# Will this change to a Trainium2 kernel pass its check?

The kernel runs 3 model parts in a row (tinyllama, hgrn, minicpm2) on the 8 cores of one Trainium2 chip. It is written with Tile and Bass and kept as a source tree under src/, which a build step joins into one file. The check builds it, runs it in the instruction-level simulator with the race detector on, and compares the outputs with a reference. The source before the change passes.

## The change

~~~diff
--- a/src/common/arena.py
+++ b/src/common/arena.py
@@ -9,9 +9,15 @@
     "parts": 12288,
     "work": 16512,
 }
-class Bank:
-    def __init__(self, tensor):
-        self.tensor, self.f, self.h = tensor, tensor[:], tensor[:].bitcast(BF16)
+class Placed:
+    def __init__(self, arena, tensor):
+        self.arena, self.tensor, self.name, self.shape = arena, tensor, tensor.name, tensor.shape
+    def __getitem__(self, key):
+        self.arena.touched[self.name] = self
+        return self.tensor[key]
+class Bank(Placed):
+    f = property(lambda self: self[:])
+    h = property(lambda self: self[:].bitcast(BF16))
 class Ring:
     def __init__(self, banks):
         self.left = [(b, ()) for b in banks]
@@ -21,7 +27,7 @@
         self.left.append((bank, marks))
 class Arena:
     def __init__(self, nc, stack):
-        self.nc, self.placed, self.retired = nc, [], {}
+        self.nc, self.touched, self.retired = nc, {}, {}
         pad = -nc.sbuf_base % 32
         base = nc.sbuf_base + pad
         self.slab = stack.enter_context(nc.sbuf_tensor("arena", [128, pad + sum(AREAS.values())], U8))
@@ -29,7 +35,7 @@
         for name, size in AREAS.items():
             self.start[name], self.end[name], self.used[name] = base, base + size, base
             base += size
-        self.banks = [Bank(stack.enter_context(nc.psum_tensor(f"bank{i}", [128, 512], F32))) for i in range(8)]
+        self.banks = [Bank(self, stack.enter_context(nc.psum_tensor(f"bank{i}", [128, 512], F32))) for i in range(8)]
         self.small, self.wide = Ring(self.banks[0:2]), Ring(self.banks[2:8])
     def tile(self, area, name, shape, dtype=BF16, at=None):
         size = (4 if dtype == F32 else 2) * _product(shape[1:])
@@ -37,9 +43,7 @@
         assert offset + size <= self.end[area], f"{name}: {size} bytes at {offset - self.start[area]} of area {area}"
         if at is None:
             self.used[area] = -(-(offset + size) // 32) * 32
-        t = self.nc.alloc_sbuf_tensor_at(name, list(shape), dtype, offset=offset)
-        self.placed.append(t)
-        return t
+        return Placed(self, self.nc.alloc_sbuf_tensor_at(name, list(shape), dtype, offset=offset))
     def retire(self, tensors, marks):
         for t in tensors:
             self.retired[t.name] = [m for m in marks if m]
--- a/src/common/context.py
+++ b/src/common/context.py
@@ -1,4 +1,4 @@
-from contextlib import ExitStack
+from contextlib import ExitStack, contextmanager
 from src.common.arena import Arena
 from src.common.exchange import Exchange
 from src.common.order import Holds, Progress
@@ -7,8 +7,8 @@
         self.tc, self.nc, self.ins, self.outs = tc, tc.nc, ins, outs
         self.stack = ExitStack()
         self.arena = Arena(tc.nc, self.stack)
-        self.hold = Holds()
-        self.pe, self.act, self.dve, self.pool = (Progress(tc, n) for n in ("pe", "act", "dve", "pool"))
+        self.section, self.hold = None, Holds(self)
+        self.pe, self.act, self.dve, self.pool = self.counters = [Progress(self, n) for n in ("pe", "act", "dve", "pool")]
         self.exchange = Exchange(self)
         self.pids = {}
         self.stream = self.consts = self.squared = None
@@ -17,7 +17,18 @@
             self.pids[engine.engine] = engine.partition_id()
         return self.pids[engine.engine]
     def progress(self):
-        return [c.now() for c in (self.pe, self.act, self.dve, self.pool)]
+        return [c.now() for c in self.counters]
+    @contextmanager
+    def critical(self, name):
+        self.section, self.arena.touched, done = name, {}, {}
+        for c in self.counters:
+            c.count = 0
+        with self.tc.tile_critical(name=name, done=done):
+            yield
+            for x in self.arena.touched.values():
+                for m in self.arena.retired.get(x.name, self.progress()):
+                    if m and m.section in (None, name):
+                        done.setdefault((m.sem, m.value), []).append(x.tensor[:])
     def hold_pool(self, *marks):
         self.hold(self.nc.gpsimd, self.pool.now(), *marks)
     def inputs(self, layer):
--- a/src/common/order.py
+++ b/src/common/order.py
@@ -1,23 +1,25 @@
 from collections import namedtuple
-Mark = namedtuple("Mark", "sem value")
+Mark = namedtuple("Mark", "sem value section", defaults=(None,))
 class Progress:
-    def __init__(self, tc, name):
-        self.sem, self.count = tc.alloc_semaphore(name), 0
+    def __init__(self, cx, name):
+        self.cx, self.sem, self.count = cx, cx.tc.alloc_semaphore(name), 0
     def tick(self, inst):
         inst.then_inc(self.sem, 1)
         self.count += 1
-        return Mark(self.sem, self.count)
+        return self.now()
     def now(self):
-        return Mark(self.sem, self.count) if self.count else None
+        return Mark(self.sem, self.count, self.cx.section) if self.count else None
 class Holds:
-    def __init__(self):
-        self.passed = {}
+    def __init__(self, cx):
+        self.cx, self.passed = cx, {}
     def __call__(self, engine, *marks):
         for m in marks:
-            if m is None or self.passed.get((engine.engine, m.sem.name), 0) >= m.value:
+            if m is None or m.section not in (None, self.cx.section):
                 continue
-            engine.wait_ge(m.sem, m.value)
-            self.passed[engine.engine, m.sem.name] = m.value
+            key = engine.engine, m.sem.name, m.section
+            if self.passed.get(key, 0) < m.value:
+                engine.wait_ge(m.sem, m.value)
+                self.passed[key] = m.value
 def run(*stages):
     for s in stages:
         for _ in s:
--- a/src/schedule.py
+++ b/src/schedule.py
@@ -1,6 +1,4 @@
-from collections import defaultdict
 from types import SimpleNamespace
-from concourse.mybir import EngineType
 from src.common.consts import Consts
 from src.common.context import Context
 from src.common.order import pause, run, step, weave
@@ -15,11 +13,17 @@
     cx = Context(tc, ins, outs)
     with cx.stack:
         t, h, m = states(cx)
-        done = {}
-        with tc.tile_critical(name="layers", done=done):
-            body(cx, t, h, m)
-            finished(cx, done, h, m)
-        stores(cx, h, m)
+        with cx.critical("prompt"):
+            prompt(cx, t, h, m)
+        with cx.critical("recurrence"):
+            recurrence(cx, t, h, m)
+        store_y0(cx, h)
+        with cx.critical("decode_attention"):
+            decode_attention(cx, h, m)
+        store_y1(cx, h)
+        with cx.critical("decode_feed_forward"):
+            decode_feed_forward(cx, m)
+        cx.nc.sync.dma_start(out=outs[2][:, :], in_=m.p.y2all[:].rearrange("p c n -> p (c n)"))
 def states(cx):
     t, h, m = SimpleNamespace(), SimpleNamespace(), SimpleNamespace()
     ti, hi, mi = cx.inputs("tinyllama"), cx.inputs("hgrn"), cx.inputs("minicpm2")
@@ -43,7 +47,7 @@
     h.y0all, h.y0T, h.y0, h.trailed, h.done, h.gate_free = t.y0all, t.y0T, t.y0, [None, None], [None, None], [None, None]
     m.keys = {}
     return t, h, m
-def body(cx, t, h, m):
+def prompt(cx, t, h, m):
     three = range(3)
     t.vectors.clear()
     cx.stream.advance()
@@ -55,12 +59,12 @@
     for i in three:
         t_entry.entry(cx, t, i)
     t_weights.shape_rotary(cx, t.p)
-    projects, attends, outputs, x1s, ins, outs, y0s = ([f(cx, t, i) for i in three] for f in (t_project.project, t_attend.attend, t_output.output, t_output.finish, t_in.ffn_in, t_out.ffn_out, t_out.finish))
     t.own.load()
     t_weights.own_columns(cx, t.p)
     t.vectors.load(t.vectors.cleared)
     h_weights.bias(cx, h.p)
     m_weights.rotary(cx, m.p)
+    projects, attends, outputs, x1s, ins, outs, t.ends = ([f(cx, t, i) for i in three] for f in (t_project.project, t_attend.attend, t_output.output, t_output.finish, t_in.ffn_in, t_out.ffn_out, t_out.finish))
     warm(cx, 8, t.p.hT[0][:, 0:4, :].rearrange("p k t -> p (k t)"), *t.hT[0])
     step(*projects[:2])
     run(projects[0])
@@ -84,44 +88,46 @@
     m_weights.shape_rotary(cx, m.p)
     run(ins[2])
     run(outs[0], outs[1])
-    step(y0s[0])
-    weave(outs[2], y0s[0])
-    step(y0s[1])
-    h.glu_done = t.glu_done
-    h.trail_free = [t.down[2]]
+    step(t.ends[0])
+    weave(outs[2], t.ends[0])
+    run(t.ends[1])
+    for i in three[:2]:
+        cx.arena.retire([h.p.y0all[i]], [h.y0all[i]])
+def recurrence(cx, t, h, m):
+    three = range(3)
+    h.glu_done, h.trail_free = t.glu_done, [t.down[2]]
     h_gates.join_columns(cx, h)
-    gates, h_x1s, h_ins = ([f(cx, h, i) for i in three] for f in (h_gates.gates, h_output.finish, h_in.ffn_in))
+    gates, x1s, ins = ([f(cx, h, i) for i in three] for f in (h_gates.gates, h_output.finish, h_in.ffn_in))
     part = cx.exchange.ends("part")
-    weave(gates[0], y0s[1])
-    step(y0s[2])
-    weave(gates[1], y0s[2])
-    h.msg_free = cx.exchange.ends("y0")
-    h.flow_free = [t.y0[2]]
+    run(gates[0])
+    step(t.ends[2])
+    weave(gates[1], t.ends[2])
+    h.msg_free, h.flow_free = cx.exchange.ends("y0"), [t.y0[2]]
     run(h_output.output(cx, h, 0, 0, *part))
     run(h_output.output(cx, h, 1, 1, *part))
     run(gates[2])
-    step(h_x1s[0])
-    weave(h_output.output(cx, h, 2, 0, *cx.exchange.ends("s0")), h_x1s[0])
-    step(h_x1s[1])
-    weave(h_ins[0], h_x1s[1])
-    step(h_x1s[2])
-    weave(h_out.ffn_out(cx, h, 0, 1, *cx.exchange.ends("s1")), h_x1s[2])
-    run(h_ins[1])
+    step(x1s[0])
+    weave(h_output.output(cx, h, 2, 0, *cx.exchange.ends("s0")), x1s[0])
+    step(x1s[1])
+    weave(ins[0], x1s[1])
+    step(x1s[2])
+    weave(h_out.ffn_out(cx, h, 0, 1, *cx.exchange.ends("s1")), x1s[2])
+    run(ins[1])
     run(h_out.ffn_out(cx, h, 1, 0, *cx.exchange.ends("s2")))
     h_out.finish(cx, h, 0)
-    run(h_ins[2])
+    run(ins[2])
     h_out.send_rows(cx, h, 0)
-    cx.arena.retire([*t.p.mixed, *t.p.x1all, t.p.wide_junk, *h.p.y0T, *h.p.x1all], cx.progress())
     run(h_out.ffn_out(cx, h, 2, 1, *cx.exchange.ends("half0")))
-    m.hidden_free = cx.pe.now()
-    cx.stream.free("wd2", m.hidden_free)
+    cx.stream.free("wd2", cx.pe.now())
+    for x, mark in ((h.p.y0all[2], h.y0all[2]), (h.p.y1all[0], h.y1all[0])):
+        cx.arena.retire([x], [mark])
+def decode_attention(cx, h, m):
     keys = m_cache.turn_keys(cx, m)
     for _ in range(5):
         step(keys)
     h_out.finish(cx, h, 1)
     h_out.finish(cx, h, 2)
-    m.y1 = h.y1[2]
-    m.early_free = [h.x1[2]]
+    m.y1, m.early_free, m.hidden_free = h.y1[2], [h.x1[2]], cx.pe.now()
     m_entry.entry(cx, m)
     m.seen["x"] = m.xall
     m_project.clear_queries(cx, m)
@@ -131,24 +137,21 @@
     m_project.project(cx, m)
     m_scores.scores(cx, m)
     m_values.values(cx, m)
+    for i in (1, 2):
+        cx.arena.retire([h.p.y1all[i]], [h.y1all[i]])
+def decode_feed_forward(cx, m):
     m_output.output(cx, m)
     m_ffn.ffn_in(cx, m)
     m_ffn.ffn_out(cx, m)
     cx.exchange.finish()
-def finished(cx, done, h, m):
-    for x, mark in [(h.p.y0all[i], h.y0all[i]) for i in range(3)] + [(h.p.y1all[i], h.y1all[i]) for i in range(3)] + [(m.p.y2all, m.y2all)]:
-        cx.arena.retire([x], [mark])
-    for x in [*cx.arena.placed, *(b.tensor for b in cx.arena.banks)]:
-        for mark in cx.arena.retired.get(x.name, cx.progress()):
-            done.setdefault((mark.sem, mark.value), []).append(x[:])
-def stores(cx, h, m):
-    nc, outs = cx.nc, cx.outs
-    with cx.tc.manual_schedule(engines={EngineType.SP}):
-        for i in range(3):
-            y0 = outs[0][128 * i : 128 * i + 128, :]
-            nc.sync.dma_start(out=y0[:, 0:NEXT_D].rearrange("t (c n) -> t c n", c=8), in_=h.p.y0all[i][:, :, 0:NEXT])
-            nc.sync.dma_start(out=y0[:, NEXT_D:].rearrange("t (c n) -> t c n", c=8), in_=h.p.y0all[i][:, :, NEXT:])
-        for i in range(3):
-            nc.sync.dma_start(out=outs[1][128 * i : 128 * i + 128, :], in_=h.p.y1all[i][:].rearrange("p c n -> p (c n)"))
-        nc.sync.dma_start(out=outs[2][:, :], in_=m.p.y2all[:].rearrange("p c n -> p (c n)"))
+    cx.arena.retire([m.p.y2all], [m.y2all])
+def store_y0(cx, h):
+    nc, out = cx.nc, cx.outs[0]
+    for i in range(3):
+        rows = out[128 * i : 128 * i + 128, :]
+        nc.sync.dma_start(out=rows[:, 0:NEXT_D].rearrange("t (c n) -> t c n", c=8), in_=h.p.y0all[i][:, :, 0:NEXT])
+        nc.sync.dma_start(out=rows[:, NEXT_D:].rearrange("t (c n) -> t c n", c=8), in_=h.p.y0all[i][:, :, NEXT:])
+def store_y1(cx, h):
+    for i in range(3):
+        cx.nc.sync.dma_start(out=cx.outs[1][128 * i : 128 * i + 128, :], in_=h.p.y1all[i][:].rearrange("p c n -> p (c n)"))
 
~~~

## Review

The diff splits one tile_critical into four and sets each counter's count to 0 at the start of each section, while the semaphores pe, act, dve and pool are still allocated once. This look follows the name tile_critical in the diff: where in the library do tile_critical and alloc_semaphore stand?

~~~text
$ grep -rnE 'tile_critical|alloc_semaphore|sem_clear|clear_sem' lib/concourse
(library or docs, not printed)
~~~

The listing points to lib/concourse/tile_rust.pyi, where alloc_semaphore stands at 734, tile_critical at 849 and a boundary helper at 1127. This look reads the declaration of tile_critical from 849: which semaphores does a section reset, and what do readers wait for?

~~~text
$ cat -n lib/concourse/tile_rust.pyi | sed -n '845,924p'
(library or docs, not printed)
~~~

The stub at 849 gives the parameters sync_engine, no_gpsimd_drain and done, but says nothing of which semaphores a section resets or what readers wait for. The behaviour may be described in prose; this look, from the same name tile_critical, asks: what do the docs say of done, of semaphores kept between sections, and of the entry and exit of a section?

~~~text
$ grep -rnE 'tile_critical|critical section|done=' docs
(library or docs, not printed)
~~~

The docs grep showed that the values listed in done are relative to the entry of their section, so that several sections may use one semaphore, and pointed to docs/trainium-docs/programming-models/02-tile.md lines 118 to 160. This look reads that passage: what conditions does done place on accesses, left-out tensors, counts from other sections and waits inside the body?

~~~text
$ cat -n docs/trainium-docs/programming-models/02-tile.md | sed -n '116,168p'
(library or docs, not printed)
~~~

Lines 147 to 168 answer: values count from entry, a left-out hand-placed tensor keeps drains, and a listed semaphore's largest value must equal its section's increments. Hazards opened: marks of an old section compared with new counts; touched tensors whose retirement mark is foreign; section-less marks listed cumulatively; holds skipped for memory Tile cannot see. Which places in src/ wait, make marks or retire?

~~~text
$ grep -rnE 'retire\(|Mark\(|wait_ge|\.value|\.count\b|alloc_semaphore|wait_critical|Progress\(|bank\.tensor|\.placed|\.passed|then_inc|sem_clear|semaphore\(' src
src/minicpm2/weights.py:23:    sem = cx.tc.alloc_semaphore("minicpm2_rotary")
src/minicpm2/weights.py:25:        nc.gpsimd.dma_start(out=p.cs[:, j, :], in_=ins[n].rearrange("o e -> (o e)").partition_broadcast(N)).then_inc(sem, 16)
src/minicpm2/weights.py:26:    p.cs_in = Mark(sem, 32)
src/minicpm2/scores.py:14:        cx.hold(nc.tensor, *free, s.operands, *s.keys.values())
src/schedule.py:114:    cx.arena.retire([*t.p.mixed, *t.p.x1all, t.p.wide_junk, *h.p.y0T, *h.p.x1all], cx.progress())
src/schedule.py:133:    m_values.values(cx, m)
src/schedule.py:140:        cx.arena.retire([x], [mark])
src/schedule.py:141:    for x in [*cx.arena.placed, *(b.tensor for b in cx.arena.banks)]:
src/schedule.py:143:            done.setdefault((mark.sem, mark.value), []).append(x[:])
src/common/arena.py:24:        self.nc, self.placed, self.retired = nc, [], {}
src/common/arena.py:27:        self.slab = stack.enter_context(nc.sbuf_tensor("arena", [128, pad + sum(AREAS.values())], U8))
src/common/arena.py:41:        self.placed.append(t)
src/common/arena.py:43:    def retire(self, tensors, marks):
src/common/stream.py:22:        self.sems = [cx.tc.alloc_semaphore(f"stream{k}") for k in range(self.SEMS)]
src/common/stream.py:55:                cx.hold(nc.sync, Mark(self.sems[k], self.counts[k]))
src/common/stream.py:60:                nc.sync.dma_start(out=part(x.tile), in_=source).then_inc(self.sems[k], 16)
src/common/stream.py:62:            x.mark = Mark(self.sems[k], self.counts[k])
src/common/order.py:5:        self.sem, self.count = tc.alloc_semaphore(name), 0
src/common/order.py:7:        inst.then_inc(self.sem, 1)
src/common/order.py:8:        self.count += 1
src/common/order.py:9:        return Mark(self.sem, self.count)
src/common/order.py:11:        return Mark(self.sem, self.count) if self.count else None
src/common/order.py:14:        self.passed = {}
src/common/order.py:17:            if m is None or self.passed.get((engine.engine, m.sem.name), 0) >= m.value:
src/common/order.py:19:            engine.wait_ge(m.sem, m.value)
src/common/order.py:20:            self.passed[engine.engine, m.sem.name] = m.value
src/common/consts.py:14:        nc, sem = self.cx.nc, self.cx.tc.alloc_semaphore(dst.name.split("/")[-1] + "_in")
src/common/consts.py:16:        nc.scalar.dma_start(out=dst[:], in_=src[:, :]).then_inc(sem, 16)
src/common/consts.py:17:        return Mark(sem, 16)
src/common/vectors.py:12:        sem = self.cx.tc.alloc_semaphore(self.name + "_in")
src/common/vectors.py:17:            self.engine.dma_start(out=dst, in_=src if isinstance(rows, slice) else src.unsqueeze(0)).then_inc(sem, 16)
src/common/vectors.py:18:        self.mark = Mark(sem, 16 * len(self.pieces))
src/common/exchange.py:13:        arrived, done = (cx.tc.alloc_semaphore(f"{name}_{end}") for end in ("in", "out"))
src/common/exchange.py:16:        end = Mark(done, pool.remote_dma_broadcast_local_sem_inc)
src/common/exchange.py:18:        return Mark(arrived, self.ARRIVALS)
src/common/context.py:11:        self.pe, self.act, self.dve, self.pool = (Progress(tc, n) for n in ("pe", "act", "dve", "pool"))
src/tinyllama/weights.py:38:    pool, sem = cx.nc.gpsimd, cx.tc.alloc_semaphore("xown_in")
src/tinyllama/weights.py:40:    pool.dma_start(out=p.xown[:, :, 0:NEXT], in_=x[:, :, bass.ds(pid * NEXT, NEXT)]).then_inc(sem, 16)
src/tinyllama/weights.py:41:    pool.dma_start(out=p.xown[:, :, NEXT:OWN], in_=x[:, :, bass.ds(pid * REST + NEXT_D, REST)]).then_inc(sem, 16)
src/tinyllama/weights.py:42:    p.xown_in = Mark(sem, 32)
(51 lines in all)
~~~

The first 40 of 51 lines showed section-less marks for stream, constants, vectors and exchange, counters ticked only in order.py among those printed, and retire calls at schedule.py 114 and 140; 11 lines stayed unprinted. From the diff's Placed and touched: which tiles are placed on explicit bytes, and who aliases y0all and y1all?

~~~text
$ grep -rnE 'at=|\.tile\(|\.offset|y0all|y1all|address_of|\.end\[|\.start\[' src
src/minicpm2/plan.py:10:    p.xall = [tile("entry", f"xall3_{i}", [128, 8, 50], at=9216 + 800 * i) for i in range(2)]
src/minicpm2/plan.py:11:    p.mixall = tile("entry", "mixall3", [64, 8, ROWS], at=10816)
src/minicpm2/plan.py:12:    p.hall = tile("parts", "hall3", [120, 8, 4 * N], at=0)
src/minicpm2/plan.py:13:    p.y2all = tile("parts", "y2all", [N, 8, OWN], at=1536)
src/schedule.py:39:    for s, names in ((t, "r hT projected turned v qkT p_read pT_read attended mixT mixed x1 x1_turned hid parts down y0 y0all"), (h, "s x1 x1_turned hid y1 y1all")):
src/schedule.py:43:    h.y0all, h.y0T, h.y0, h.trailed, h.done, h.gate_free = t.y0all, t.y0T, t.y0, [None, None], [None, None], [None, None]
src/schedule.py:139:    for x, mark in [(h.p.y0all[i], h.y0all[i]) for i in range(3)] + [(h.p.y1all[i], h.y1all[i]) for i in range(3)] + [(m.p.y2all, m.y2all)]:
src/schedule.py:149:            nc.sync.dma_start(out=y0[:, 0:NEXT_D].rearrange("t (c n) -> t c n", c=8), in_=h.p.y0all[i][:, :, 0:NEXT])
src/schedule.py:150:            nc.sync.dma_start(out=y0[:, NEXT_D:].rearrange("t (c n) -> t c n", c=8), in_=h.p.y0all[i][:, :, NEXT:])
src/schedule.py:152:            nc.sync.dma_start(out=outs[1][128 * i : 128 * i + 128, :], in_=h.p.y1all[i][:].rearrange("p c n -> p (c n)"))
src/common/arena.py:30:            self.start[name], self.end[name], self.used[name] = base, base + size, base
src/common/arena.py:34:    def tile(self, area, name, shape, dtype=BF16, at=None):
src/common/arena.py:36:        offset = self.used[area] if at is None else self.start[area] + at
src/common/arena.py:37:        assert offset + size <= self.end[area], f"{name}: {size} bytes at {offset - self.start[area]} of area {area}"
src/common/arena.py:46:    def reuse(self, area, at=0):
src/common/arena.py:47:        self.used[area] = self.start[area] + at
src/common/stream.py:24:        size = cx.arena.end["ring"] - cx.arena.start["ring"]
src/common/stream.py:37:            x.tile = cx.arena.tile("ring", x.name, x.shape, at=lo)
src/common/vectors.py:7:        self.stage = cx.arena.tile("const", name + "_rows", [self.rows, 128 * step])
src/common/vectors.py:8:        self.cols = cx.arena.tile("const", name + "_cols", [128, len(names)], F32)
src/common/exchange.py:8:        return self._send(name, every, mine, after, repeat="R p f -> S p R f")
src/common/exchange.py:21:        every = cx.arena.tile("const", "hello", [128, 8, 1], F32)
src/tinyllama/ffn_out.py:27:    s.y0all[i] = cx.exchange.gather(f"y0r{i}", s.next.y0all[i][:], y[:])
src/tinyllama/plan.py:30:    p.wide_junk = tile("entry", "wide_junk", [128, 2048], at=0)
src/tinyllama/plan.py:32:    p.stage.append(tile("work", "stage2", [128, 8, 256], at=8192))
src/hgrn/ffn_out.py:16:    s.y1all[i] = cx.exchange.gather(f"y1r{i}", s.p.y1all[i][:], s.p.y1[i][:], s.y1[i])
src/hgrn/plan.py:8:    p.y0T = [tile("entry", f"y0T{i}", [128, 8, 258], at=4128 * i) for i in three]
src/hgrn/plan.py:9:    p.y0all = [tile("mix", f"y0all{i}", [128, 8, 256], at=4096 * i) for i in three]
src/hgrn/plan.py:10:    p.mixed = [tile("parts", f"mixed2_{i}", [128, 8, 192], at=4096 * i) for i in three]
src/hgrn/plan.py:11:    p.x1all = [tile("entry", f"x1all2_{i}", [128, 8, 258], at=4128 * i) for i in three]
src/hgrn/plan.py:12:    p.parts = [tile("parts", f"parts2_{i}", [128, 8, 192], at=4096 * i) for i in three]
src/hgrn/plan.py:13:    p.y1all = [tile("entry", f"y1all{i}", [128, 8, 192], at=3072 * i) for i in three]
src/hgrn/plan.py:14:    p.gate = tile("work", "gate_a", [128, 3, 128], F32, at=8192), tile("work", "gate_b", [64, 3, 128], F32, at=9728)
src/hgrn/plan.py:15:    p.soft = tile("work", "soft_a", [128, 3, 128], F32, at=11264), tile("work", "soft_b", [64, 3, 128], F32, at=12800)
src/hgrn/plan.py:16:    p.hid = [tile("work", f"hid2_{i}", [128, 512], at=at) for i, at in enumerate((6144, 7168, 14336))]
src/hgrn/plan.py:17:    p.stage = [tile("work", f"stage_h{i}", [128, 8, 192], at=3072 * i) for i in range(2)]
~~~

The listing showed aliases in area entry, where y1all shares bytes with y0T, x1all2 and wide_junk, and that y0all and y1all are filled by exchange.gather, so their retirement marks are arrival marks without a section. From the diff's h_out.finish and ffn_out: who permits peers to write y1all once retire of x1all has gone, and which marks cross into decode_attention?

~~~text
$ cat -n src/hgrn/ffn_out.py | sed -n '1,60p'
1	from src.common.reduce import add_parts, groups_of, send_partial
2	from src.common.types import ALU
3	from src.hgrn.config import BLOCKS, OWN, T
4	def ffn_out(cx, s, i, slot, *free):
5	    p = s.p
6	    w, here = cx.stream.get("wd2")
7	    hid = [p.hid[i][:, T * k : T * k + T] for k in range(BLOCKS)]
8	    s.parts[i] = yield from send_partial(cx, f"half{i}", p.stage[slot], p.parts[i], groups_of(OWN), hid, [w[:, k, :] for k in range(BLOCKS)], here, s.hid[i], *free)
9	def finish(cx, s, i):
10	    nc, p = cx.nc, s.p
11	    bank, m = add_parts(cx, p.parts[i], slice(0, T), s.parts[i])
12	    cx.hold(nc.vector, m, s.x1[i])
13	    s.y1[i] = cx.dve.tick(nc.vector.tensor_tensor(p.y1[i][:], bank.f[:, 0:OWN], p.x1[:, i, :], ALU.add))
14	    cx.arena.wide.give(bank, s.y1[i])
15	def send_rows(cx, s, i):
16	    s.y1all[i] = cx.exchange.gather(f"y1r{i}", s.p.y1all[i][:], s.p.y1[i][:], s.y1[i])
~~~

The listings above name src/common/exchange.py: its gather fills y0all and y1all, and its lines 16 and 18 make marks without a section. This look asks: which marks does a send hold before it starts, how are the arrival and completion semaphores chosen, and which tiles are passed to the remote transfer?

~~~text
$ cat -n src/common/exchange.py | sed -n '1,50p'
1	from src.common.order import Mark
2	from src.common.types import F32, I32
3	class Exchange:
4	    ARRIVALS = 16
5	    def __init__(self, cx):
6	        self.cx, self.sent = cx, []
7	    def gather(self, name, every, mine, *after):
8	        return self._send(name, every, mine, after, repeat="R p f -> S p R f")
9	    def scatter(self, name, every, mine, *after):
10	        return self._send(name, every, mine, after, rearrange="R p (S f) -> S p R f")
11	    def _send(self, name, every, mine, after, **pattern):
12	        cx, pool = self.cx, self.cx.nc.gpsimd
13	        arrived, done = (cx.tc.alloc_semaphore(f"{name}_{end}") for end in ("in", "out"))
14	        cx.hold(pool, *after)
15	        pool.remote_dma_broadcast_einops(every.bitcast(I32), mine.bitcast(I32), remote_sem=arrived, local_sem=done, **pattern)
16	        end = Mark(done, pool.remote_dma_broadcast_local_sem_inc)
17	        self.sent.append((name, end))
18	        return Mark(arrived, self.ARRIVALS)
19	    def open(self):
20	        cx, t = self.cx, self.cx.consts.minus_half
21	        every = cx.arena.tile("const", "hello", [128, 8, 1], F32)
22	        self.opened = self.gather("hello", every[:], t[:], cx.consts.half_ready)
23	    def ends(self, *kinds):
24	        return [end for name, end in self.sent if name.startswith(kinds)]
25	    def finish(self):
26	        self.cx.hold(self.cx.nc.gpsimd, self.opened, *self.ends(""))
~~~

hgrn/ffn_out.py 9-16 and exchange.py 11-18 show that a send holds its own after marks, that y1all arrival marks have no section, and that finish holds s.x1[i], for i = 1 and 2 a mark of the earlier section; permission from peers comes through partial messages, still to be weighed. From schedule.py in the diff: do any ticks occur in states, before a section opens?

~~~text
$ cat -n src/schedule.py | sed -n '14,93p'
14	def build(tc, ins, outs):
15	    cx = Context(tc, ins, outs)
16	    with cx.stack:
17	        t, h, m = states(cx)
18	        done = {}
19	        with tc.tile_critical(name="layers", done=done):
20	            body(cx, t, h, m)
21	            finished(cx, done, h, m)
22	        stores(cx, h, m)
23	def states(cx):
24	    t, h, m = SimpleNamespace(), SimpleNamespace(), SimpleNamespace()
25	    ti, hi, mi = cx.inputs("tinyllama"), cx.inputs("hgrn"), cx.inputs("minicpm2")
26	    cx.consts = Consts(cx)
27	    names, pieces = own_rows(h_weights.vectors(hi) + m_weights.vectors(mi))
28	    t.vectors = h.vectors = m.vectors = Vectors(cx, "late", names, pieces, cx.nc.gpsimd)
29	    t.own = Vectors(cx, "own_g", ["g", "g+"], t_weights.own_pieces(cx, ti), cx.nc.gpsimd)
30	    t.gains = Vectors(cx, "gains", range(16), t_weights.gain_pieces(ti), cx.nc.scalar, step=4)
31	    gate = lambda d, i: Gate(lambda: d.get(i))
32	    tl, hl, ml = t_weights.loads(cx, ti), h_weights.loads(hi), m_weights.loads(mi)
33	    t.x1all, t.y0T, h.mixed, h.x1all, h.parts, m.seen = {}, {}, {}, {}, {}, {}
34	    rotary = lambda: t_weights.rotary(cx, t.p)
35	    cx.stream = Stream(cx, [*tl[:6], rotary, *tl[6:-1], gate(t.x1all, 1), tl[-1], *hl[:-1], gate(h.mixed, 1), hl[-1], gate(h.x1all, 2), *ml[:3], gate(m.seen, "x"), *ml[3:]])
36	    t.p = t_plan.plan(cx)
37	    h.p = h_plan.plan(cx, t.p)
38	    m.p = m_plan.plan(cx, h.p)
39	    for s, names in ((t, "r hT projected turned v qkT p_read pT_read attended mixT mixed x1 x1_turned hid parts down y0 y0all"), (h, "s x1 x1_turned hid y1 y1all")):
40	        for n in names.split():
41	            setattr(s, n, {})
42	    t.glu_done, t.next = None, h.p
43	    h.y0all, h.y0T, h.y0, h.trailed, h.done, h.gate_free = t.y0all, t.y0T, t.y0, [None, None], [None, None], [None, None]
44	    m.keys = {}
45	    return t, h, m
46	def body(cx, t, h, m):
47	    three = range(3)
48	    t.vectors.clear()
49	    cx.stream.advance()
50	    cx.consts.identity()
51	    t.gains.load()
52	    cx.consts.masks()
53	    cx.exchange.open()
54	    t.gains.turn()
55	    for i in three:
56	        t_entry.entry(cx, t, i)
57	    t_weights.shape_rotary(cx, t.p)
58	    projects, attends, outputs, x1s, ins, outs, y0s = ([f(cx, t, i) for i in three] for f in (t_project.project, t_attend.attend, t_output.output, t_output.finish, t_in.ffn_in, t_out.ffn_out, t_out.finish))
59	    t.own.load()
60	    t_weights.own_columns(cx, t.p)
61	    t.vectors.load(t.vectors.cleared)
62	    h_weights.bias(cx, h.p)
63	    m_weights.rotary(cx, m.p)
64	    warm(cx, 8, t.p.hT[0][:, 0:4, :].rearrange("p k t -> p (k t)"), *t.hT[0])
65	    step(*projects[:2])
66	    run(projects[0])
67	    step(projects[2])
68	    run(projects[1])
69	    weave(attends[0], projects[2])
70	    step(attends[1], attends[1])
71	    run(outputs[0], attends[1])
72	    t.vectors.turn()
73	    t.own.turn()
74	    step(attends[2], attends[2])
75	    run(outputs[1])
76	    step(x1s[0])
77	    weave(attends[2], x1s[0])
78	    run(outputs[2])
79	    step(x1s[1])
80	    t_in.join_columns(cx, t)
81	    weave(ins[0], x1s[1], pause(5), x1s[2])
82	    run(ins[1])
83	    h_weights.forget_bias(cx, h)
84	    m_weights.shape_rotary(cx, m.p)
85	    run(ins[2])
86	    run(outs[0], outs[1])
87	    step(y0s[0])
88	    weave(outs[2], y0s[0])
89	    step(y0s[1])
90	    h.glu_done = t.glu_done
91	    h.trail_free = [t.down[2]]
92	    h_gates.join_columns(cx, h)
93	    gates, h_x1s, h_ins = ([f(cx, h, i) for i in three] for f in (h_gates.gates, h_output.finish, h_in.ffn_in))
~~~

Lines 14-45 of schedule.py show no tick inside states itself, though constructors called there stay unread; lines 47-93 show the body up to the first hgrn generators. The diff's now() gives None while a section's count is 0, and its Holds compares marks by section. Which other code uses now(), progress(), hold_pool or ranks marks by value, and which marks does it hand to remote sends?

~~~text
$ grep -rnE '\.now\(|progress\(|hold_pool|hold\(nc\.gpsimd|hold\(pool|max\(|sorted\(|\.free\(|exchange\.(gather|scatter|ends)|getattr\(' src
src/minicpm2/output.py:11:    cx.stream.free("wo3", m)
src/minicpm2/output.py:18:    s.x1all = cx.exchange.gather("x13", p.xall[1][:], p.xm[1][:], end, stat)
src/minicpm2/values.py:28:    cx.stream.free("v3", m)
src/minicpm2/values.py:34:    s.mixall = cx.exchange.gather("mix3", p.mixall[:], p.mix[:].rearrange("p g i c -> p (g i c)"), end)
src/minicpm2/project.py:18:    cx.stream.free("wqkv3", m)
src/minicpm2/project.py:34:    cx.hold_pool(s.hidden_free)
src/minicpm2/ffn.py:19:    cx.stream.free("wgu3", m)
src/minicpm2/ffn.py:28:    s.hall = cx.exchange.gather("hid3", p.hall[:], p.hT[:], end)
src/minicpm2/ffn.py:34:    cx.stream.free("wd3", m)
src/minicpm2/ffn.py:38:    s.y2all = cx.exchange.gather("y2", p.y2all[:], p.y2[:], end)
src/minicpm2/scores.py:25:    cx.stream.free("k3", m)
src/minicpm2/entry.py:14:        cx.hold_pool(*s.early_free)
src/minicpm2/entry.py:24:    s.xall = cx.exchange.gather("x3", p.xall[0][:], p.xm[0][:], end, stat)
src/schedule.py:94:    part = cx.exchange.ends("part")
src/schedule.py:98:    h.msg_free = cx.exchange.ends("y0")
src/schedule.py:104:    weave(h_output.output(cx, h, 2, 0, *cx.exchange.ends("s0")), h_x1s[0])
src/schedule.py:108:    weave(h_out.ffn_out(cx, h, 0, 1, *cx.exchange.ends("s1")), h_x1s[2])
src/schedule.py:110:    run(h_out.ffn_out(cx, h, 1, 0, *cx.exchange.ends("s2")))
src/schedule.py:114:    cx.arena.retire([*t.p.mixed, *t.p.x1all, t.p.wide_junk, *h.p.y0T, *h.p.x1all], cx.progress())
src/schedule.py:115:    run(h_out.ffn_out(cx, h, 2, 1, *cx.exchange.ends("half0")))
src/schedule.py:116:    m.hidden_free = cx.pe.now()
src/schedule.py:117:    cx.stream.free("wd2", m.hidden_free)
src/schedule.py:142:        for mark in cx.arena.retired.get(x.name, cx.progress()):
src/common/norm.py:10:    cx.hold_pool(m, cx.consts.ready)
src/common/reduce.py:26:    return cx.exchange.scatter(name, every[:], stage[:].rearrange("p c n -> p (c n)"), *ends)
src/common/stream.py:35:            left = [(a, min(b, lo), y) for a, b, y in live if a < lo] + [(max(a, hi), b, y) for a, b, y in live if b > hi]
src/common/exchange.py:14:        cx.hold(pool, *after)
src/common/context.py:19:    def progress(self):
src/common/context.py:20:        return [c.now() for c in (self.pe, self.act, self.dve, self.pool)]
src/common/context.py:21:    def hold_pool(self, *marks):
src/common/context.py:22:        self.hold(self.nc.gpsimd, self.pool.now(), *marks)
src/tinyllama/ffn_out.py:12:    s.parts[i] = yield from send_partial(cx, f"part{i}", p.stage[slot], p.parts[i], groups_of(NEXT, REST), hid, rows, here, s.hid[i], s.attended[2], *cx.exchange.ends("mix"))
src/tinyllama/ffn_out.py:13:    s.down[i] = cx.pe.now()
src/tinyllama/ffn_out.py:15:        cx.stream.free("wd", s.down[i])
src/tinyllama/ffn_out.py:26:    s.y0T[i] = cx.exchange.gather(f"y0t{i}", s.next.y0T[i][:], p.y0m[i][:], out, stat)
src/tinyllama/ffn_out.py:27:    s.y0all[i] = cx.exchange.gather(f"y0r{i}", s.next.y0all[i][:], y[:])
src/tinyllama/output.py:10:    s.mixed[i] = yield from send_partial(cx, f"mix{i}", p.stage[i % 2], p.mixed[i], groups_of(NEXT, REST), lhs, [w[:, k, :] for k in range(2)], here, s.mixT[i], *cx.exchange.ends(f"mix{i - 2}"))
src/tinyllama/output.py:12:        cx.stream.free("wo", cx.pe.now())
src/tinyllama/output.py:23:    s.x1_turned[i] = cx.pe.now()
src/tinyllama/output.py:25:    s.x1all[i] = cx.exchange.gather(f"x1{i}", p.x1all[i][:], p.x1m[i][:], end, stat)
(61 lines in all)
~~~

Local now() uses and send marks were printed up to 40 of 61 lines: hidden_free guards project.py 34, early_free entry.py 14, and most of the printed sends pass marks, while y0r at tinyllama/ffn_out.py 27 passes none; no ranking by value among the printed lines. tick in order.py counts only ticked instructions, so section-final values miss later unticked ones. Which engine statements stand without tick?

~~~text
$ grep -rnE '^ +(nc|cx\.nc|self\.cx\.nc|pool|self\.engine|engine|self\.nc)\.?(vector|scalar|gpsimd|tensor|any)?\.(tensor|matmul|transpose|activation|memset|copy|iota|select|mul|add|affine|local|partition|stream|dma)[a-z_]*\(' src
src/minicpm2/values.py:22:        nc.tensor.matmul(out.f[64 * c : 64 * c + 64, 0 : ROWS // 2], p.v[:], own, start=True, stop=True)
src/minicpm2/weights.py:25:        nc.gpsimd.dma_start(out=p.cs[:, j, :], in_=ins[n].rearrange("o e -> (o e)").partition_broadcast(N)).then_inc(sem, 16)
src/minicpm2/entry.py:10:    nc.tensor.matmul(cols.f[:, 0:N], y[:, 0:128], pick, start=True, stop=True)
src/common/consts.py:16:        nc.scalar.dma_start(out=dst[:], in_=src[:, :]).then_inc(sem, 16)
src/common/vectors.py:17:            self.engine.dma_start(out=dst, in_=src if isinstance(rows, slice) else src.unsqueeze(0)).then_inc(sem, 16)
src/tinyllama/weights.py:40:    pool.dma_start(out=p.xown[:, :, 0:NEXT], in_=x[:, :, bass.ds(pid * NEXT, NEXT)]).then_inc(sem, 16)
src/tinyllama/weights.py:41:    pool.dma_start(out=p.xown[:, :, NEXT:OWN], in_=x[:, :, bass.ds(pid * REST + NEXT_D, REST)]).then_inc(sem, 16)
src/tinyllama/attend.py:32:        nc.tensor.matmul(bank.f[:, 0 : n - T], q, k[:, 0 : n - T], start=True, stop=True)
src/tinyllama/attend.py:33:    nc.tensor.matmul(bank.f[:, n - T : n], cx.consts.eye[:], cx.consts.mask[:], start=True, stop=False)
src/hgrn/weights.py:20:    cx.nc.gpsimd.dma_start(out=p.b_o[:], in_=cx.inputs("hgrn")["b_o"][:].partition_broadcast(128)).then_inc(sem, 16)
~~~

The unticked statements printed are PE matmuls in three files and DMA loads with semaphores of their own. A skipped mark could also have carried a send's completion past a section without a listed key, so the source buffers of sends decide. Where are early_free, msg_free, flow_free, trail_free and the message tiles xm, x1m and y0m placed, written and held?

~~~text
$ grep -rnE 'early_free|msg_free|flow_free|trail_free|gate_free|glu_done|reuse\(|p\.xm\b|x1m|y0m|p\.y1\b' src
src/minicpm2/output.py:16:    end = turn_out(cx, p.xb, OWN, p.xm[1], s.vectors.col("m_g_m", 2), b)
src/minicpm2/output.py:17:    stat = squares(cx, p.junk[0:N, 0:OWN], p.x1[:], p.xm[1][0:N].bitcast(F32)[:, N : N + 1], s.x1)
src/minicpm2/output.py:18:    s.x1all = cx.exchange.gather("x13", p.xall[1][:], p.xm[1][:], end, stat)
src/minicpm2/plan.py:14:    arena.reuse("early", 13312)
src/minicpm2/plan.py:15:    p.xm = [tile("early", f"xm3_{i}", [128, 50]) for i in range(2)]
src/minicpm2/plan.py:22:    arena.reuse("work", 6144)
src/minicpm2/entry.py:7:    y, pick = p.y1[2], cx.consts.eye[:, FIRST : FIRST + N]
src/minicpm2/entry.py:13:    for x in p.xm:
src/minicpm2/entry.py:14:        cx.hold_pool(*s.early_free)
src/minicpm2/entry.py:17:    cx.act.tick(nc.scalar.activation(p.xm[0][:, 0:N], cols.f[:, 0:N], ACT.Copy, scale=gains[:, 0:1]))
src/minicpm2/entry.py:18:    end = cx.act.tick(nc.scalar.activation(p.xm[0][0:HALF, N : 2 * N], cols.f[0:HALF, N : 2 * N], ACT.Copy, scale=gains[0:HALF, 1:2]))
src/minicpm2/entry.py:20:    cx.hold(nc.vector, r, *s.early_free)
src/minicpm2/entry.py:23:    stat = squares(cx, p.junk[0:N, 0:OWN], p.res[:], p.xm[0][0:N].bitcast(F32)[:, N : N + 1], s.res)
src/minicpm2/entry.py:24:    s.xall = cx.exchange.gather("x3", p.xall[0][:], p.xm[0][:], end, stat)
src/schedule.py:42:    t.glu_done, t.next = None, h.p
src/schedule.py:43:    h.y0all, h.y0T, h.y0, h.trailed, h.done, h.gate_free = t.y0all, t.y0T, t.y0, [None, None], [None, None], [None, None]
src/schedule.py:90:    h.glu_done = t.glu_done
src/schedule.py:91:    h.trail_free = [t.down[2]]
src/schedule.py:98:    h.msg_free = cx.exchange.ends("y0")
src/schedule.py:99:    h.flow_free = [t.y0[2]]
src/schedule.py:124:    m.early_free = [h.x1[2]]
src/common/arena.py:46:    def reuse(self, area, at=0):
src/tinyllama/ffn_out.py:24:    out = turn_out(cx, y, 256, p.y0m[i], s.vectors.col("h_g_a", 2), end, s.vectors.ready)
src/tinyllama/ffn_out.py:25:    stat = squares(cx, p.junk[:, 0:NEXT], y[:, 0:NEXT], p.y0m[i][:].bitcast(F32)[:, 128:129], end)
src/tinyllama/ffn_out.py:26:    s.y0T[i] = cx.exchange.gather(f"y0t{i}", s.next.y0T[i][:], p.y0m[i][:], out, stat)
src/tinyllama/output.py:22:    end = turn_out(cx, xb, 256, p.x1m[i], s.own.cols[:], b, s.own.ready)
src/tinyllama/output.py:24:    stat = squares(cx, p.junk[:], p.x1[:, i, :], p.x1m[i][:].bitcast(F32)[:, 128:129], s.x1[i])
src/tinyllama/output.py:25:    s.x1all[i] = cx.exchange.gather(f"x1{i}", p.x1all[i][:], p.x1m[i][:], end, stat)
src/tinyllama/plan.py:15:    cx.arena.reuse("early", 1024)
src/tinyllama/plan.py:18:    cx.arena.reuse("early", 13312)
src/tinyllama/plan.py:20:    p.y0m = [tile("early", f"y0m{i}", [128, 258]) for i in three]
src/tinyllama/plan.py:23:    p.x1m = [tile("flow", f"x1m{i}", [128, 258]) for i in three]
src/tinyllama/ffn_in.py:35:            read, s.glu_done = glu_columns(cx, p.glu, blocks(p.hid[i][:, 0:512]), blocks(g[0].f), blocks(u[0].f), p.row[i][:], 4, 128, marks[7], line, s.glu_done)
src/tinyllama/ffn_in.py:44:    glu_columns(cx, p.glu, one(hid[:, 512:640]), one(f[:, 0:128]), one(f[:, 128:256]), p.row[i][:], 1, 128, marks[10], line, s.glu_done)
src/tinyllama/ffn_in.py:45:    read, s.glu_done = glu_columns(cx, p.glu, one(hid[0:64, 640:768]), one(f[0:64, 256:384]), one(f[64:128, 256:384]), p.row[i][:], 1, 64, cx.dve.now())
src/tinyllama/ffn_in.py:47:    s.hid[i] = s.glu_done
src/hgrn/ffn_out.py:13:    s.y1[i] = cx.dve.tick(nc.vector.tensor_tensor(p.y1[i][:], bank.f[:, 0:OWN], p.x1[:, i, :], ALU.add))
src/hgrn/ffn_out.py:16:    s.y1all[i] = cx.exchange.gather(f"y1r{i}", s.p.y1all[i][:], s.p.y1[i][:], s.y1[i])
src/hgrn/gates.py:47:    cx.hold(nc.vector, mark, line, s.gate_free[h])
src/hgrn/gates.py:64:    cx.hold(nc.vector, feed, s.trailed[h], *(s.trail_free if i == 0 else ()))
(55 lines in all)
~~~

minicpm2/plan.py 14 and tinyllama/plan.py 18 both reuse area early from offset 13312; line 19 of the latter was not printed, so whether xm3 meets y0m stays open; entry.py 14 and 20 hold early_free, now a foreign mark. The printed part omitted 15 of 55 lines, likely hgrn's message tiles, so that placement stays open.

## Verdict

1. One critical section becomes four. Counts restart at 0, Holds skips marks of other sections, and done lists only touched tiles.
2. Counts: before, one section held absolute values. Now, by 02-tile.md 147 and 157, listed values count from entry, and Tile adds the entry count of a listed semaphore to the waits of the body. Context.critical lists the final counts for touched tiles not retired. Closed for the four counters.
3. Marks without a section (exchange.py 18, stream.py 62) are still waited for. y0all and y1all are touched by ffn_out.py 27 and 16 and by schedule.py, so each arrival key enters one section. Closed by the complete grep for y0all and y1all.
4. Skipped local marks: before, Holds waited; now, at the edges of sections with done, Tile orders uses of one listed tensor, and of tensors that alloc_sbuf_tensor_at placed on shared bytes under different names (02-tile.md 153-154); early_free is such a skipped mark. Cached APs would leave a tile out, which costs drains by line 160; not read completely, open but likely harmless.
5. Peers' writes: y1r1 and y1r2 follow finish, which waits for arrivals of half1 and half2 (hgrn/ffn_out.py 8-16). Those partials were sent in recurrence, likely after the reads of x1all2.
6. Heaviest risk: if xm3 meets the bytes of y0m, the end of y0m's send has a mark of its own (exchange.py 16), which critical does not list. early_free likely carried it. Pool's own earlier recurrence sends likely follow msg_free in program order. hgrn lines were unread, so open.
7. Deadlock: new waits point to earlier sections, whose messages are likely all sent there. It likely passes.

Forecast: passes.

## The check

~~~text
tile_stack_tinyllama_hgrn_minicpm2.py: 44 modules, 1461 lines
Relative error of output 0 in the simulator: 4.346e-03
Relative error of output 1 in the simulator: 6.054e-03
Relative error of output 2 in the simulator: 5.971e-03
1 passed
~~~

## What the pass rests on

The changed kernel passed with relative errors of 4.346e-03, 6.054e-03 and 5.971e-03. The documented rule that listed values count from a section's entry makes the restart of the counters in context.py, seen in the diff, a candidate for the deciding count. How do the restart, the closing list and the call of tile_critical stand in the changed file?

~~~text
$ cat -n src/common/context.py | sed -n '1,45p'
1	from contextlib import ExitStack, contextmanager
2	from src.common.arena import Arena
3	from src.common.exchange import Exchange
4	from src.common.order import Holds, Progress
5	class Context:
6	    def __init__(self, tc, ins, outs):
7	        self.tc, self.nc, self.ins, self.outs = tc, tc.nc, ins, outs
8	        self.stack = ExitStack()
9	        self.arena = Arena(tc.nc, self.stack)
10	        self.section, self.hold = None, Holds(self)
11	        self.pe, self.act, self.dve, self.pool = self.counters = [Progress(self, n) for n in ("pe", "act", "dve", "pool")]
12	        self.exchange = Exchange(self)
13	        self.pids = {}
14	        self.stream = self.consts = self.squared = None
15	    def pid(self, engine):
16	        if engine.engine not in self.pids:
17	            self.pids[engine.engine] = engine.partition_id()
18	        return self.pids[engine.engine]
19	    def progress(self):
20	        return [c.now() for c in self.counters]
21	    @contextmanager
22	    def critical(self, name):
23	        self.section, self.arena.touched, done = name, {}, {}
24	        for c in self.counters:
25	            c.count = 0
26	        with self.tc.tile_critical(name=name, done=done):
27	            yield
28	            for x in self.arena.touched.values():
29	                for m in self.arena.retired.get(x.name, self.progress()):
30	                    if m and m.section in (None, name):
31	                        done.setdefault((m.sem, m.value), []).append(x.tensor[:])
32	    def hold_pool(self, *marks):
33	        self.hold(self.nc.gpsimd, self.pool.now(), *marks)
34	    def inputs(self, layer):
35	        return {k[len(layer) + 1 :]: v for k, v in self.ins.items() if k.startswith(layer + "_")}
~~~

Lines 24-25 of context.py restart the four counters right before tile_critical opens, and lines 28-31 list their final counts in done for the touched tiles that have no retirement. Line 168 of 02-tile.md asks that the body add exactly its largest listed value on every path. Does the check refuse the kernel when only this restart is removed?

Lines 24-25 of context.py restart pe, act, dve and pool at each section, because, for a semaphore listed in done, Tile takes listed values and the waits of the body as relative to the section's entry and adds the entry count itself. Without the restart, prompt stays as it is, but recurrence lists its own increments plus those of prompt. The body then adds less than the largest listed value, which 02-tile.md line 161 says stops the compile. Its waits would also ask for the entry count twice, so a deadlock would be likely if the build did not stop first.

~~~diff
--- a/src/common/context.py
+++ b/src/common/context.py
@@ -21,8 +21,6 @@
     @contextmanager
     def critical(self, name):
         self.section, self.arena.touched, done = name, {}, {}
-        for c in self.counters:
-            c.count = 0
         with self.tc.tile_critical(name=name, done=done):
             yield
             for x in self.arena.touched.values():
~~~

Likely refused at the build, with no core run: at the close of section recurrence Tile should report that the body adds less to a counter such as pe, act, dve or pool than the largest value listed in done.

~~~text
tile_stack_tinyllama_hgrn_minicpm2.py: 44 modules, 1459 lines
E   concourse.bass_interp.DeadlockException: Deadlock detected!
Core 6 deadlocked waiting for Sem101 (pe), sem=134 is_ge 271 in I-4195
Core 6 deadlocked waiting for Sem104 (pool), sem=9 is_ge 18 in I-4179
Core 6 deadlocked waiting for Sem103 (dve), sem=130 is_ge 258 in I-2033
Core 6 deadlocked waiting for Sem103 (dve), sem=130 is_ge 257 in I-2048
Core 6 deadlocked waiting for Sem163 (s1_in), sem=0 is_ge 16 in I-2329
(cores stuck: [0, 1, 2, 3, 4, 5, 6, 7]; every core's waits and its program are in check.log)
1 failed
~~~

## Why

The change passes with counters that context.py lines 24-25 set to 0 before each section. According to 02-tile.md, for a semaphore listed in done=, Tile keeps counting until the context closes and raises a body's own wait_ge by the count reached when its section is entered. Removing the restart alone gave a deadlock of the run: core 6 stood at pe 134 waiting for 271, and at pool 9 waiting for 18. That bears out the restart; the runs do not isolate the skipped foreign marks in Holds or the retire lists.

The verdict was right, but the forecast of a refusal dropped that page's condition that Tile can count the shortfall. Here the build went through and the cores hung.

In these runs, waits on these counters numbered from their section's entry held, and numbering carried on from earlier sections deadlocked.

Read before the verdict: lib/concourse/tile_rust.pyi:845-924, docs/trainium-docs/programming-models/02-tile.md:116-168, src/hgrn/ffn_out.py:1-60, src/common/exchange.py:1-50, src/schedule.py:14-93.
